# Will this change to a Trainium2 kernel pass its check?

The kernel runs 3 model parts in a row (pythia, gemma, granited) on the 8 cores of one Trainium2 chip. It is written with Tile and Bass and kept as a source tree under src/, which a build step joins into one file. The check builds it, runs it in the instruction-level simulator with the race detector on, and compares the outputs with a reference. The source before the change passes.

## The change

~~~diff
--- a/src/gemma/loads.py
+++ b/src/gemma/loads.py
@@ -20,15 +20,17 @@
         (table[:, i], L.ins[name][:, :].rearrange("(c t) e -> t c e", t=TC)[:, chunks])
         for i, name in enumerate(("cos", "sin"))
     ])
-def gate_up(L, g, rows, pace):
+def gate_up(L, g, rows, pace, part="", first=0, end=CORES, left=True):
     cols = JG * P
-    w = L.w_gu[g] = L.place(f"w_gu{g}", [P, KD, 2, cols], BF16)
+    if g not in L.w_gu:
+        L.w_gu[g] = L.place(f"w_gu{g}", [P, KD, 2, cols], BF16)
+    w = L.w_gu[g]
     srcs = [
         L.ins[name][:, g * cols : (g + 1) * cols].rearrange("(r f) c -> r f c", r=CORES)
         for name in ("w_gate", "w_up")
     ]
     moves = []
-    for r in range(0, CORES, rows):
+    for r in range(first, end, rows):
         for j in range(2):
             for m in range(2):
                 dst = w[:, : 2 * CORES, m, :].rearrange("p (r j) c -> p r j c", j=2)
@@ -36,11 +38,11 @@
                     dst[:, r : r + rows, j, :],
                     srcs[m][r : r + rows, j * P : (j + 1) * P, :].rearrange("r p c -> p r c"),
                 ))
-    for j in range(2):
-        left = 2 * P + 16 * j
+    for j in range(2) if left else ():
+        at = 2 * P + 16 * j
         for m in range(2):
-            moves.append((w[:, 2 * CORES + j, m, :], srcs[m][:, left : left + 16, :]))
-    return Load(f"gate_up{g}", w, moves, pace)
+            moves.append((w[:, 2 * CORES + j, m, :], srcs[m][:, at : at + 16, :]))
+    return Load(f"gate_up{g}{part}", w, moves, pace)
 def w_down(L, parts):
     L.w_down.update((n, L.place(f"w_down{n}", [P, MJ, 2 * DS], BF16)) for n in parts)
     src = L.ins["w_down"][:, :].rearrange("(g p i) c -> g p i c", g=NG, i=JG)
@@ -62,7 +64,8 @@
     yield L.w_o.load(stacked(L.ins["w_o"]))
     yield gains(L)
     yield gate_up(L, 0, rows=1, pace=8)
-    yield gate_up(L, 1, rows=1, pace=8)
+    yield gate_up(L, 1, rows=1, pace=8, part="a", end=CORES // 2)
+    yield gate_up(L, 1, rows=2, pace=8, first=CORES // 2, left=False)
     yield gate_up(L, 2, rows=2, pace=8)
     yield w_down(L, [0, 1, 2, 3])
 
--- a/src/gemma/oproj.py
+++ b/src/gemma/oproj.py
@@ -86,6 +86,7 @@
     L.nc.scalar.copy(L.x1t[c][:, 2 * P :], L.ps_left[c][:].rearrange("p m i -> p (m i)"))
 def step_hx(L, c):
     L.rows.gather(L.t[f"h2T{c // 2}"][:, c % 2], L.x1t[c][:], GATHER, ("x1t", c))
+    L.h2_sent = L.nc.gpsimd.nop()
 def h2_tile(L, k, first, n):
     b, j = divmod(k, 2)
     at_ = ROWS * (CORES * j + b) if k < 2 * CORES else 2 * P + ROWS * (k - 2 * CORES)
--- a/src/gemma/stage_up.py
+++ b/src/gemma/stage_up.py
@@ -61,8 +61,10 @@
     L.arena.enter("g_mid")
     L.hid = [L.place(f"hid{h}", [P, MJ, 2, TC], BF16) for h in range(2)]
 def load(L):
+    section = L.loads.until("gate_up1a")
+    L.stream.hold_section(section, L.h2_arrived, "leave the DMA engines to the exchanges of the first chunk")
     section = L.loads.until("gate_up1")
-    L.stream.hold_section(section, L.h2_arrived, "leave the DMA engines to the exchanges of the first chunk")
+    L.stream.hold_section(section, L.h2_sent, "behind the gather of the last chunk's rows")
     L.loads.until("gate_up2")
     L.loads.until("w_down3")
 def run(L):
~~~

## Review

The change splits the load gate_up1 in two and holds the second part behind a new instruction on gpsimd. How do the loads, their moves and their pace work in src/gemma/loads.py?

~~~text
$ cat -n src/gemma/loads.py | sed -n '1,80p'
1	from src.common.names import BF16, CORES, P
2	from src.common.stream import Load
3	from src.common.weights import Weight, by_partition, stacked
4	from src.gemma.config import D, DS, HD, JG, KD, MJ, NCH, NG, TC
5	def gain_a(L):
6	    L.ga_raw = L.shelf("tables").tile("ga_raw", [P, KD], BF16)
7	    return Load("gain_a", L.ga_raw, [(L.ga_raw[:], L.ins["g_a"].rearrange("(p k) -> p k", p=P))])
8	def gains(L):
9	    L.gains_raw = L.shelf("tables").tile("gains_raw", [P, 3, DS], BF16)
10	    rows = [CORES, P // CORES, DS]
11	    return Load("gains", L.gains_raw, [
12	        (L.gains_raw[:, i, :], L.ins[name][:].rearrange("(b o f) -> b o f", b=CORES, o=1).to_broadcast(rows))
13	        for i, name in enumerate(("g_a2", "g_m", "g_m2"))
14	    ])
15	def rotary_tables(L, c):
16	    n, chunks = (1, slice(0, 1)) if c == 0 else (NCH - 1, slice(1, NCH))
17	    table = L.place("rotary", [P, 2, n, P], BF16, c * 512)
18	    L.rotary.append(table)
19	    return Load(f"rotary{c}", table, [
20	        (table[:, i], L.ins[name][:, :].rearrange("(c t) e -> t c e", t=TC)[:, chunks])
21	        for i, name in enumerate(("cos", "sin"))
22	    ])
23	def gate_up(L, g, rows, pace):
24	    cols = JG * P
25	    w = L.w_gu[g] = L.place(f"w_gu{g}", [P, KD, 2, cols], BF16)
26	    srcs = [
27	        L.ins[name][:, g * cols : (g + 1) * cols].rearrange("(r f) c -> r f c", r=CORES)
28	        for name in ("w_gate", "w_up")
29	    ]
30	    moves = []
31	    for r in range(0, CORES, rows):
32	        for j in range(2):
33	            for m in range(2):
34	                dst = w[:, : 2 * CORES, m, :].rearrange("p (r j) c -> p r j c", j=2)
35	                moves.append((
36	                    dst[:, r : r + rows, j, :],
37	                    srcs[m][r : r + rows, j * P : (j + 1) * P, :].rearrange("r p c -> p r c"),
38	                ))
39	    for j in range(2):
40	        left = 2 * P + 16 * j
41	        for m in range(2):
42	            moves.append((w[:, 2 * CORES + j, m, :], srcs[m][:, left : left + 16, :]))
43	    return Load(f"gate_up{g}", w, moves, pace)
44	def w_down(L, parts):
45	    L.w_down.update((n, L.place(f"w_down{n}", [P, MJ, 2 * DS], BF16)) for n in parts)
46	    src = L.ins["w_down"][:, :].rearrange("(g p i) c -> g p i c", g=NG, i=JG)
47	    return Load(f"w_down{parts[-1]}", [L.w_down[n] for n in parts], [
48	        (L.w_down[n][:, JG * g : JG * (g + 1), :], src[g][:, :, 2 * DS * n : 2 * DS * (n + 1)])
49	        for n in parts for g in range(NG)
50	    ], pace=6)
51	def all_loads(L):
52	    yield gain_a(L)
53	    L.w_k, L.w_v = (Weight(L, name, P, ((0, KD),)) for name in ("w_k", "w_v"))
54	    L.w_q = Weight(L, "w_q", HD, ((0, KD // 2), (KD // 2, KD)))
55	    L.w_o = Weight(L, "w_o", D, ((0, 1), (1, 2)))
56	    yield L.w_k.load(by_partition(L.ins["w_k"]))
57	    yield L.w_v.load(by_partition(L.ins["w_v"]))
58	    yield rotary_tables(L, 0)
59	    for half in range(2):
60	        yield L.w_q.load(by_partition(L.ins["w_q"]), half)
61	    yield rotary_tables(L, 1)
62	    yield L.w_o.load(stacked(L.ins["w_o"]))
63	    yield gains(L)
64	    yield gate_up(L, 0, rows=1, pace=8)
65	    yield gate_up(L, 1, rows=1, pace=8)
66	    yield gate_up(L, 2, rows=2, pace=8)
67	    yield w_down(L, [0, 1, 2, 3])
~~~

The diff shows that the default left=True puts the remainder moves in part a, that ranks 4 to 7 go to the second part, and that both parts write one tile. How does src/common/stream.py order, pace and hold the sections?

~~~text
$ cat -n src/common/stream.py | sed -n '1,80p'
1	from collections import deque
2	from contextlib import contextmanager
3	from src.common.order import behind
4	LANES = 16
5	PACED = 8
6	class Load:
7	    def __init__(self, key, tiles, moves, pace=0):
8	        self.key, self.moves, self.pace = key, moves, pace
9	        self.tiles = tiles if isinstance(tiles, list) else [tiles]
10	class Stream:
11	    def __init__(self, tc):
12	        self.tc, self.nc = tc, tc.nc
13	        self.ring = deque(tc.alloc_semaphore(f"lane{n}") for n in range(LANES))
14	        self.seen = []
15	    def take(self, n):
16	        lanes = [self.ring[i] for i in range(n)]
17	        self.ring.rotate(-n)
18	        return lanes
19	    @contextmanager
20	    def section(self, name):
21	        done = {}
22	        with self.tc.tile_critical(name=name, done=done) as section:
23	            yield Section(self, done, section)
24	        self.seen.append(section)
25	    def follow(self, owner, loads):
26	        return LoadList(self, owner, loads)
27	    def load(self, queue, out, in_):
28	        self.seen.append(queue.dma_start(out=out, in_=in_).ins)
29	    def hold_section(self, section, inst, why):
30	        behind(self.tc, section, inst.ins, why)
31	class Section:
32	    def __init__(self, stream, done, critical):
33	        self.stream, self.done, self.critical = stream, done, critical
34	        self.count, self.paced, self.turn = {}, None, 0
35	    def issue(self, load):
36	        sp, last = self.stream.nc.sync, {}
37	        if load.pace:
38	            self.paced = self.paced or self.stream.take(PACED)
39	        else:
40	            (lane,) = self.stream.take(1)
41	            if lane in self.count:
42	                sp.wait_ge(lane, self.count[lane])
43	        for out, in_ in load.moves:
44	            if load.pace:
45	                lane = self.paced[self.turn % load.pace]
46	                self.turn += 1
47	            if load.pace and lane in self.count:
48	                sp.wait_ge(lane, self.count[lane])
49	            sp.dma_start(out=out, in_=in_).then_inc(lane, 16)
50	            self.count[lane] = last[lane] = self.count.get(lane, 0) + 16
51	        for lane, count in last.items():
52	            self.done.setdefault((lane, count), []).extend(load.tiles)
53	        return last
54	class LoadList:
55	    def __init__(self, stream, owner, loads):
56	        self.stream, self.owner, self.loads = stream, owner, iter(loads)
57	        self.tiles, self.sections = {}, 0
58	    def issue(self, name, loads):
59	        with self.stream.section(f"{self.owner}_{name}") as section:
60	            for load in loads:
61	                section.issue(load)
62	        self.tiles.update((load.key, load.tiles[0]) for load in loads)
63	        return section.critical
64	    def until(self, key):
65	        loads = []
66	        while not loads or loads[-1].key != key:
67	            loads.append(next(self.loads))
68	        return self.issue(key if isinstance(key, str) else "_".join(map(str, key)), loads)
69	    def some(self, n):
70	        self.sections += 1
71	        return self.issue(f"some{self.sections}", [next(self.loads) for _ in range(n)])
72	    def __getitem__(self, key):
73	        return self.tiles[key]
~~~

The diff holds the sections gate_up1a and gate_up1 in load() of stage_up.py behind L.h2_arrived and L.h2_sent. In what order does stage_up.py run the loads and the products?

~~~text
$ cat -n src/gemma/stage_up.py | sed -n '1,80p'
1	from src.common.names import ACTF, ALU, BF16, CORES, P
2	from src.common.pe import accumulate
3	from src.common.relay import relay
4	from src.gemma.config import JG, KD, MJ, TC
5	from src.gemma.oproj import h2_tile
6	def tokens(ps):
7	    return ps[:].rearrange("p c (s i) -> p c s i", s=CORES)
8	def pairs(L, m, g, i, first, n):
9	    w = L.w_gu[g][:, :, m, :].rearrange("p k (f i) -> p k i f", i=JG)
10	    return [(w[:, k, i, :], h2_tile(L, k, first, n)) for k in range(KD)]
11	def project_up(L, key, m, g, i, first, n, arrival=False):
12	    ps = L.ps_u[key, m] = L.acc([P, n, TC])
13	    every = pairs(L, m, g, i, first, n)
14	    if arrival:
15	        accumulate(L.nc, tokens(ps), every[0:1], stop=False)
16	        L.h2_arrived = L.nc.tensor.nop()
17	    accumulate(L.nc, tokens(ps), every[arrival:], start=not arrival)
18	def gelu(L, key, n):
19	    L.act[key] = L.place("act", [P, n, TC], BF16, bufs=4)
20	    L.nc.scalar.activation(L.act[key][:], L.ps_u[key, 0][:], ACTF.Gelu_apprx_tanh)
21	def multiply_up(L, key, g, i, first, n):
22	    L.nc.vector.tensor_tensor(
23	        L.hid[first // 2][:, JG * g + i, first % 2 : first % 2 + n, :], L.act[key][:],
24	        L.ps_u[key, 1][:], ALU.mult,
25	    )
26	def step_w(L, c, i):
27	    project_up(L, (c, i), 0, 0, i, c, 1, (c, i) == (0, 0))
28	def step_u(L, c, i):
29	    project_up(L, (c, i), 1, 0, i, c, 1)
30	def step_g(L, c, i):
31	    gelu(L, (c, i), 1)
32	def step_gm(L, c, i):
33	    multiply_up(L, (c, i), 0, i, c, 1)
34	FIRST = [(1, 0, i) for i in range(JG)] + [(1, 1, 0), (1, 1, 1)] + [(2, 0, i) for i in range(JG)] + [(1, 1, 2)]
35	LATER = ([(2, 1, 0), (2, 1, 1)], [(2, 1, 2)])
36	def gate_up_units(L, name, units):
37	    n = len(units)
38	    gate, up = ([L.ring(bank, [P, 2, TC]) for _ in range(min(n, 2))] for bank in ("gate", "up"))
39	    act = [L.place("act", [P, 2, TC], BF16, bufs=4) for _ in gate]
40	    def products(u):
41	        g, h, i = units[u]
42	        return [(tokens(ps[u % 2]), pairs(L, m, g, i, 2 * h, 2)) for m, ps in enumerate((gate, up))]
43	    def multiply(u):
44	        g, h, i = units[u]
45	        return L.nc.vector.tensor_tensor(L.hid[h][:, JG * g + i], act[u % 2][:], up[u % 2][:], ALU.mult)
46	    def tiles(pe, acted, multiplied):
47	        done = {(pe, 2 * n): [*gate, *up], (acted, n): [*gate, *act], (multiplied, n): [*up, *act]}
48	        weights = {g: u + 1 for u, (g, _, _) in enumerate(units)}
49	        halves = {h: u + 1 for u, (_, h, _) in enumerate(units)}
50	        for g, u in weights.items():
51	            done.setdefault((pe, 2 * u), []).append(L.w_gu[g])
52	        for h, u in halves.items():
53	            done.setdefault((pe, 2 * u), []).append(L.t[f"h2T{h}"])
54	            done.setdefault((multiplied, u), []).append(L.hid[h])
55	        return done
56	    relay(
57	        L.tc, name, n, products, tiles=tiles, dve=multiply,
58	        act=lambda u: L.nc.scalar.activation(act[u % 2][:], gate[u % 2][:], ACTF.Gelu_apprx_tanh),
59	    )
60	def enter_mid(L):
61	    L.arena.enter("g_mid")
62	    L.hid = [L.place(f"hid{h}", [P, MJ, 2, TC], BF16) for h in range(2)]
63	def load(L):
64	    section = L.loads.until("gate_up1")
65	    L.stream.hold_section(section, L.h2_arrived, "leave the DMA engines to the exchanges of the first chunk")
66	    L.loads.until("gate_up2")
67	    L.loads.until("w_down3")
68	def run(L):
69	    with L.nc.named_scope("up1"):
70	        gate_up_units(L, "gate_up", FIRST)
71	def run_later(L, n):
72	    gate_up_units(L, f"gate_up{n}", LATER[n - 1])
~~~

The diff puts a nop on gpsimd after the gather in step_hx, and the calling order is unknown so far. Which scripts order step_hx, step_w, load and the stage entries, and which code uses sync?

~~~text
$ grep -rnE '"hx|hx\b|step_w|stage_up|enter_mid|arena\.enter|nc\.sync|def behind|g_up|gpsimd\.(nop|dma)' src
src/pythia/stage_out.py:24:            L.stream.load(nc.sync, xs[:, tiles, at : at + c], x[:, tiles, cols])
src/pythia/stage_out.py:26:                L.stream.load(nc.sync, bs[:, n, at : at + c], ins[name][cols].partition_broadcast(P))
src/schedule.py:5:from src.gemma import stage_up as gemma_up
src/schedule.py:15:STAGES = "p_norm p_attn p_up p_out g_attn g_mid g_up g_down g_rows".split()
src/schedule.py:23:    enter = program.arena.enter
src/schedule.py:42:    enter("g_up")
src/gemma/plan.py:23:    "h2T0": area(127.5, 9, "g_attn", "g_up"),
src/gemma/plan.py:33:    "w_gu1": area(77.5, 27, "g_up"),
src/gemma/plan.py:34:    "w_gu2": area(27, 27, "g_up", "g_rows"),
src/gemma/plan.py:35:    "w_down0": area(0, 10.25, "g_up", "r0c"),
src/gemma/plan.py:36:    "w_down1": area(10.25, 10.25, "g_up", "r1c"),
src/gemma/plan.py:37:    "w_down2": area(107, 10.25, "g_up", "r1d"),
src/gemma/plan.py:38:    "w_down3": area(117.25, 10.25, "g_up", "r1d"),
src/gemma/plan.py:47:    "acc": banks(0, 4, "p_out", "g_up"),
src/gemma/plan.py:48:    "turned": banks(4, 2, "p_out", "g_up"),
src/gemma/plan.py:49:    "short": banks(6, 2, "p_out", "g_up"),
src/gemma/plan.py:50:    "gate": banks(6, 2, "g_up", "g_rows"),
src/gemma/plan.py:51:    "up": banks(4, 2, "g_up", "g_rows"),
src/gemma/stage_attention.py:4:from src.gemma import stage_up as up
src/gemma/stage_attention.py:16:    "rd": oproj.step_rd, "h": oproj.step_h, "th2": oproj.step_th2, "he": oproj.step_he, "hx": oproj.step_hx,
src/gemma/stage_attention.py:17:    "w": up.step_w, "u": up.step_u, "g": up.step_g, "gm": up.step_gm,
src/gemma/stage_attention.py:18:    "add_one_to_gains": add_one_to_gains, "take_x_rows": take_x_rows, "mid": up.enter_mid,
src/gemma/stage_down.py:7:from src.gemma.stage_up import run_later
src/gemma/stage_down.py:55:    L.arena.enter("g_rows")
src/gemma/stage_up.py:26:def step_w(L, c, i):
src/gemma/stage_up.py:60:def enter_mid(L):
src/gemma/stage_up.py:61:    L.arena.enter("g_mid")
src/gemma/oproj.py:87:def step_hx(L, c):
src/common/handover.py:12:        return (queue or self.nc.sync).dma_start(out=self.out[where], in_=in_, **cond)
src/common/stream.py:36:        sp, last = self.stream.nc.sync, {}
src/common/order.py:18:def behind(tc, later, earlier, why):
src/common/exchange.py:95:    def behind_arrival(self, reader):
src/granited/layer.py:16:        self.sent = self.nc.gpsimd.nop()
src/granited/plan.py:9:    "table32": area(151.5, 0.75, "g_up", "r2e"),
src/granited/plan.py:10:    "consts": area(72, 5, "g_up", "r2e"),
src/granited/plan.py:13:    "products": banks(4, 4, "g_up", "r2e"),
src/granited/plan.py:18:    "g_up": ((0, "k0 58.5 k1 54 kv 63 q0 67.5 v0 147.5 v1 20.5 o0 161.5 o1 165.5 gu0 174.5 gu1 182.5 gu2 190.5"),),
src/granited/loads.py:42:            quiet = stage == "g_up" or stage != "g_down" and key in QUIET[l].split()
src/granited/stage_decoder.py:43:        stages = {f"r{l}{part}": (lambda stage: lambda: L.arena.enter(stage))(f"r{l}{part}") for part in "abcde"}
src/granited/stage_decoder.py:46:            "go": lambda: wait_behind(L, L.nc.sync, L.sent),
(42 lines in all)
~~~

stream.py imports behind from src/common/order.py, and hold_section calls it with the section and the instruction. What edge does it make?

~~~text
$ cat -n src/common/order.py | sed -n '1,70p'
1	from contextlib import nullcontext
2	from concourse import mybir
3	def run_script(script, table, *args, bulk=iter(()), nc=None):
4	    for word in script.split():
5	        if word.isdigit():
6	            for _ in range(int(word)):
7	                next(bulk, None)
8	            continue
9	        cut = next(n for n in (len(word) - 1, len(word) - 2, len(word)) if word[:n] in table)
10	        name, digits = word[:cut], word[cut:]
11	        numbers = [int(digits)] if digits.startswith("-") else map(int, digits)
12	        with nc.named_scope(word) if nc else nullcontext():
13	            table[name](*args, *numbers)
14	    for _ in bulk:
15	        pass
16	def no_dep(tc, later, earlier, why):
17	    tc.declare_no_dep(later, earlier, reason=why)
18	def behind(tc, later, earlier, why):
19	    tc.add_manual_dep(
20	        later, earlier.name, mybir.DependencyInfo(mybir.DependencyClass.Sync, mybir.DependencyReason.DATA), reason=why
21	    )
22	def see_all(tc, engine, done):
23	    nop = engine.nop()
24	    for ins in done:
25	        behind(tc, nop.ins, ins, "wait here, not at the exit")
~~~

order.py shows that behind adds a Sync edge from the later section onto the earlier instruction. In what order does src/schedule.py call the stages and loads of the gemma layer?

~~~text
$ cat -n src/schedule.py | sed -n '1,80p'
1	from src.common.arena import area
2	from src.common.program import Layer
3	from src.gemma import stage_attention as gemma_attention
4	from src.gemma import stage_down as gemma_down
5	from src.gemma import stage_up as gemma_up
6	from src.gemma.layer import Gemma
7	from src.gemma.tables import spread_gain_a
8	from src.granited import stage_decoder as decoder
9	from src.granited.layer import Granited
10	from src.pythia import stage_attention as pythia_attention
11	from src.pythia import stage_norm as pythia_norm
12	from src.pythia import stage_out as pythia_out
13	from src.pythia.config import NT
14	from src.pythia.plan import WINDOWS
15	STAGES = "p_norm p_attn p_up p_out g_attn g_mid g_up g_down g_rows".split()
16	STAGES += [f"r{l}{part}" for l in range(3) for part in "abcde"]
17	SHARED = {
18	    "consts": area(206.75, 1, "p_norm", "r2e"),
19	    "y0": area(77.5, 20, "p_out", "g_attn"),
20	    "y1": area(54, 4.5, "g_rows", "r0a"),
21	}
22	def run(program):
23	    enter = program.arena.enter
24	    pythia, gemma, granited = Layer(program, "pythia", WINDOWS), Gemma(program), Granited(program)
25	    pythia_norm.run(pythia)
26	    enter("p_attn")
27	    pythia_attention.run(pythia)
28	    enter("p_up")
29	    pythia_attention.run_up(pythia)
30	    enter("p_out")
31	    pythia_out.load_residual(pythia)
32	    gemma.load_early()
33	    pythia_out.begin(pythia)
34	    first = gemma_attention.first_steps(gemma, pythia.y)
35	    for i in range(NT):
36	        pythia_out.run_tile(pythia, i, first)
37	        if i == 0:
38	            spread_gain_a(gemma)
39	            gemma.build_early()
40	    enter("g_attn")
41	    gemma_attention.run(gemma)
42	    enter("g_up")
43	    gemma_up.load(gemma)
44	    granited.load_early()
45	    gemma_up.run(gemma)
46	    enter("g_down")
47	    gemma_down.begin(gemma)
48	    granited.build_early()
49	    decoder.run(granited, gemma_down.Beside(gemma))
~~~

The schedule grep pointed to stage_attention.py line 16 for hx. In what script order do hx and w stand, and which one is last?

~~~text
$ cat -n src/gemma/stage_attention.py | sed -n '1,80p'
1	from src.common.names import BF16, P
2	from src.common.order import run_script
3	from src.gemma import attention, oproj, qkv
4	from src.gemma import stage_up as up
5	from src.gemma.config import NCH, TC
6	from src.gemma.tables import add_one_to_gains, alloc_rows, take_x_rows
7	TABLE = {
8	    "sq": qkv.step_sq, "rs": qkv.step_rs, "rp": qkv.step_rp, "tx": qkv.step_tx, "xe": qkv.step_xe, "k": qkv.step_k,
9	    "v": qkv.step_v, "kve": qkv.step_kve, "kvx": qkv.step_kvx, "rk": qkv.step_rk, "qa": qkv.step_qa,
10	    "q": qkv.step_q, "rq": qkv.step_rq, "tk": qkv.step_tk, "tq": qkv.step_tq, "ke": qkv.step_ke, "qe": qkv.step_qe,
11	    "s": attention.step_s, "th": attention.step_th, "mm": attention.step_mm, "ex": attention.step_ex,
12	    "pn": attention.step_pn, "tp": attention.step_tp, "pe": attention.step_pe, "a": attention.step_a,
13	    "me": attention.step_me, "o": oproj.step_o, "od": oproj.step_od, "oc": oproj.step_oc, "px": oproj.step_px,
14	    "ap": oproj.step_ap, "ya": oproj.step_ya, "yg": oproj.step_yg, "ts": oproj.step_ts, "ra": oproj.step_ra,
15	    "rb": oproj.step_rb, "x1": oproj.step_x1, "yc": oproj.step_yc, "tz": oproj.step_tz, "rc": oproj.step_rc,
16	    "rd": oproj.step_rd, "h": oproj.step_h, "th2": oproj.step_th2, "he": oproj.step_he, "hx": oproj.step_hx,
17	    "w": up.step_w, "u": up.step_u, "g": up.step_g, "gm": up.step_gm,
18	    "add_one_to_gains": add_one_to_gains, "take_x_rows": take_x_rows, "mid": up.enter_mid,
19	    "rows": lambda L: L.open_window("rows"),
20	    "warm": lambda L, n: L.consts.warm_up(L.acc([P, 512]), n), "settle": lambda L: L.exchange.settle(1),
21	}
22	STEPS = """
23	sq0 rs0 rp0 kve0 kvx0 settle tx10 sq1 tx11 xe10 xe11 tx12 rs1
24	xe12 rp1 q0 k1 v1 rq0 qa1 kve1 rk0 kvx1 take_x_rows rows sq2 tx20 tx21 xe20 tx22 q1 xe22 xe21 tq0 tk0 qe0 qa2 ke0
25	rq1 s0 k2 th0 mm0 ex0 tx30 sq3 v2 pn0 rs2 xe30 rp2 tp0 tx31 q2 xe31 pe0 rs3 rk1 kve2 a0 tx32
26	kvx2 me0 tq1 o00 qe1 o01 od00 o02 oc01 o03 od02 tk1 oc03 o04 ke1 o05 xe32 px00 rp3 o06 oc05 s1
27	od06 o07 th1 od04 k3 oc07 mm1 px01 ex1 v3 pn1 rq2 qa3 kve3 kvx3 add_one_to_gains rk2 tq2 tp1 q3 pe1 qe2 tk2 a1
28	ke2 rq3 me1 s2 o10 th2 o11 ap0 oc11 mm2 od10 ex2 tq3 o12 o13 ya0 od12 qe3 pn2 ts0 oc13 yg0 o14
29	o15 ra0 tp2 rk3 rb0 oc15 o16 o17 px10 oc17 x10 pe2 tk3 od14 yc0 a2 od16 me2 tz0 ke3 px11 o20 rc0
30	s3 rd0 od20 o21 o22 h0 oc21 o23 th3 o24 th20 mm3 o25 warm4 he0 od24 ex3 hx0 pn3 tp3 o26 pe3 warm2 od26 oc23
31	o27 oc25 a3 oc27 ap1 me3 px21 o30 ya1 o31 oc31 ts1 o32 warm3 ra1 yg1 o33 rb1 od22 oc33 x11 px20 o34
32	o35 od30 yc1 od32 tz1 px30 mid w00 rc1 rd1 h1 g00 oc35 th21 u00 he1 hx1 o36 od36 ap2 ya2 ts2 o37 ra2
33	gm00 w01 rb2 oc37 od34 yg2 px31 x12 yc2 tz2 u01 rc2 rd2 h2 w02 th22 g02 w10 he2 hx2 ap3 g10 g01
34	gm01 u10 ya3 ts3 w11 ra3 yg3 rb3 x13 u11 yc3 g11 tz3 u02 rc3 rd3 h3 w12 gm02 gm10 th23 w20 he3
35	hx3 u20 g20 w21 gm20 u21 g21 g12 w22 gm21 u12 g22 u22 gm22 gm12 w30 gm11 u30 w31 u31 g31 w32
36	gm31 u32 g32 g30 gm30 gm32
37	"""
38	def first_steps(L, y0):
39	    L.x = y0
40	    step = lambda do: lambda *numbers: do(L, *numbers)
41	    steps = {name: step(TABLE[name]) for name in ("tx", "xe", "k", "v", "qa")}
42	    return {**steps, "exp": lambda: L.nc.scalar.preload_act_table_set("exp_and_others")}
43	def run(L):
44	    alloc_rows(L)
45	    L.qT = L.place("qT", [P, 2, NCH, TC], BF16)
46	    L.kT = L.place("kT", [P, 2, NCH, TC], BF16)
47	    L.kv_mine = L.place("kv_mine", [P, NCH, 2, TC], BF16)
48	    L.loads.until("gate_up0")
49	    run_script(STEPS, TABLE, L, nc=L.nc)
~~~

The script at lines 22 to 36 has hx3 last of the hx steps, before g_up, so h2_sent is the nop after hx3. In stream.py each section is a tile_critical with a done map, and the lane counts start at zero in every section. Which doc pages describe tile_critical and done?

~~~text
$ grep -rnE 'tile_critical|done=|`done`' docs
(library or docs, not printed)
~~~

The grep pointed to docs/trainium-docs/programming-models/02-tile.md, lines 118 to 160, and said that values count from the entry of the section. What are the exact rules for two sections that write one tile or share a semaphore?

~~~text
$ cat -n docs/trainium-docs/programming-models/02-tile.md | sed -n '116,175p'
(library or docs, not printed)
~~~

02-tile.md says that counts run from the entry, an increment waits for the previous section's count, and a done section may be given a Sync edge. The schedule grep named src/common/exchange.py with behind_arrival at line 95. Which engine sends, and what does the gather wait for?

~~~text
$ cat -n src/common/exchange.py | sed -n '30,109p'
30	            self.wait_sent(0)
31	    def settle_key(self, key):
32	        for i in reversed(range(len(self.sent))):
33	            if self.sent[i][4] == key:
34	                self.wait_sent(i)
35	    def wait_sent(self, i):
36	        window, slot, n, source, _ = self.sent.pop(i)
37	        window.cc.wait_inc(slot, n, acquire_for_writing=[source], block_collective=True)
38	        window.free_sent.append(slot)
39	class Window:
40	    def __init__(self, exchange, name, buffers, slots, counted, wait):
41	        self.exchange, self.counted = exchange, counted
42	        every = [b[:] for b in buffers]
43	        sems = RING if exchange.windows == 1 else slots
44	        self.block = exchange.tc.collective(replica_groups=GROUP, sems=sems, shared_outs=every, stream=name)
45	        self.cc = self.block.__enter__()
46	        self.free, self.free_sent = list(self.cc.sems)[-slots:], []
47	        if wait:
48	            self.cc.wait_entry_barrier(synchronizes=every)
49	            self.close()
50	    def close(self):
51	        if self.block:
52	            self.block.__exit__(None, None, None)
53	            self.block = None
54	    def slot(self):
55	        return self.free.pop(0)
56	    def sent_slot(self):
57	        if not self.counted:
58	            return None
59	        self.exchange.settle(IN_FLIGHT - 1)
60	        return self.free_sent.pop() if self.free_sent else self.slot()
61	    def gather(self, out, in_, pattern, key=None, **sizes):
62	        self._broadcast("repeat", out, in_, pattern, key, sizes)
63	    def scatter(self, out, in_, pattern, key=None, **sizes):
64	        self._broadcast("rearrange", out, in_, pattern, key, sizes)
65	    def _broadcast(self, form, out, in_, pattern, key, sizes):
66	        sent, recv = self.sent_slot(), self.slot()
67	        inc = self.cc.remote_dma_broadcast_einops(
68	            out, in_, remote_sem=recv, local_sem=sent, sizes=sizes or None, **{form: pattern}
69	        )
70	        self.close()
71	        self.exchange.seen.append(self.cc.wait_inc(recv, inc, acquire=[out]).ins)
72	        if self.counted:
73	            n = self.exchange.nc.gpsimd.remote_dma_broadcast_local_sem_inc
74	            self.exchange.sent.append((self, sent, n, in_, key))
75	        else:
76	            self.exchange.seen.append(self.cc.last_trigger.ins)
77	    def send(self, moves_of, engines, out, source, arrivals, key=None):
78	        sent, recv = self.sent_slot(), self.slot()
79	        ends = set()
80	        for arm in self.exchange.tc.SwitchCoreId([ENG.Pool], n=128):
81	            rank = arm.logical % CORES
82	            moves = moves_of(rank)
83	            self.cc.remote_dma_fused(transfers_to(arm, moves, recv.sem, engines), local_sem=sent)
84	            ends.add(len(moves) * engines)
85	            if arrivals(rank):
86	                self.cc.wait_inc(recv, arrivals(rank), acquire=[out])
87	        (end,) = ends
88	        self.exchange.sent.append((self, sent, end, source, key))
89	    def to_pair(self, halves, mine, key=None):
90	        self.send(lambda rank: [
91	            (peer, halves[:, rank % 2], mine) for peer in (rank & ~1, rank | 1)
92	        ], DMA_ENGINES // 2, halves, mine, lambda rank: DMA_ENGINES, key)
93	    def take_own(self, out, source, parts, parts_of):
94	        self.send(lambda rank: [(rank, *part) for part in parts_of(rank)], 1, out, source, lambda rank: parts)
95	    def behind_arrival(self, reader):
96	        for signal in self.cc.barrier_signals:
97	            no_dep(self.exchange.tc, reader.ins, signal, "the arrival comes after the entry barrier")
98	def transfers_to(arm, moves, sem, engines):
99	    me = arm.pa.phys
100	    first = arm.logical - arm.logical % CORES
101	    routed = []
102	    for rank, dst, src in moves:
103	        phys = logical_to_physical_core_id(first + rank, arm.node_id_4 & 1, trn_type="TRN2")
104	        routed.append((bin(get_dma_mask_from_physical(me, phys)).count("1"), rank, phys, dst, src))
105	    taken, transfers = 0, []
106	    for _, _, phys, dst, src in sorted(routed, key=lambda r: r[:2]):
107	        free = get_dma_mask_from_physical(me, phys) & ~taken
108	        mask = sum(1 << e for e in [e for e in range(DMA_ENGINES) if free >> e & 1][:engines])
109	        taken |= mask
~~~

stage_up.py imports relay from src/common/relay.py and gives it the products and the done tiles. In what order does the relay of the up stage read the weights on tensor, and does its body hold a wait of its own for w_gu1?

~~~text
$ cat -n src/common/relay.py | sed -n '1,30p'
1	from src.common.pe import accumulate
2	def relay(tc, name, n, products, act, dve=None, tiles=lambda pe, acted, multiplied: {}):
3	    nc = tc.nc
4	    pe, acted, multiplied = (tc.alloc_semaphore(f"{name}_{e}") if e else None for e in ("pe", "act", dve and "dve"))
5	    readers = (acted, multiplied) if dve else (acted,)
6	    m = len(readers)
7	    with tc.tile_critical(name=name, done=tiles(pe, acted, multiplied)):
8	        for u in range(n):
9	            for (bank, pairs), reader in zip(products(u), readers):
10	                if u >= 2:
11	                    nc.tensor.wait_ge(reader, u - 1)
12	                accumulate(nc, bank, pairs).then_inc(pe, 1)
13	        for u in range(n):
14	            nc.scalar.wait_ge(pe, m * u + 1)
15	            if dve and u >= 2:
16	                nc.scalar.wait_ge(multiplied, u - 1)
17	            act(u).then_inc(acted, 1)
18	        for u in range(n if dve else 0):
19	            nc.vector.wait_ge(acted, u + 1)
20	            nc.vector.wait_ge(pe, m * u + 2)
21	            dve(u).then_inc(multiplied, 1)
~~~

exchange.py lines 70 and 71 show that the gather closes its block and then calls wait_inc on the arrivals with acquire=[out]. Which settles and slot limits stand ahead of hx3 in exchange.py?

~~~text
$ cat -n src/common/exchange.py | sed -n '1,31p'
1	from typing import NamedTuple
2	import concourse.bass as bass
3	from concourse.libnrt import PhysicalAddress, get_dma_mask_from_physical, logical_to_physical_core_id
4	from src.common.names import CORES, ENG, GROUP
5	from src.common.order import no_dep
6	GATHER = "R p f -> S p R f"
7	SCATTER = "R p S f -> S p R f"
8	RING = 64
9	IN_FLIGHT = 6
10	DMA_ENGINES = 16
11	class Spec(NamedTuple):
12	    buffers: dict
13	    arrivals: int
14	    counted: bool = False
15	    wait: bool = False
16	    @property
17	    def slots(self):
18	        return self.arrivals + (IN_FLIGHT if self.counted else 0)
19	class Exchange:
20	    def __init__(self, tc):
21	        self.tc, self.nc = tc, tc.nc
22	        self.sent = []
23	        self.seen = []
24	        self.windows = 0
25	    def open(self, name, buffers, slots, counted=False, wait=False):
26	        self.windows += 1
27	        return Window(self, name, buffers, slots, counted, wait)
28	    def settle(self, left=0):
29	        while len(self.sent) > left:
30	            self.wait_sent(0)
31	    def settle_key(self, key):
~~~

relay.py lines 7 to 12 wait on no lane, so the weights' order rests on done; exchange.py lines 28 to 30 show that settles wait on sends, not on loads. Does the check agree with a pass?

## Verdict

1. The change loads w_gu1 in two sections and holds the second behind h2_sent, the gpsimd nop after hx3, instead of h2_arrived on tensor.
2. Coverage: part a moves ranks 0 to 3 and all four remainders; the second moves ranks 4 to 7 by r=4 and r=6 with rows=2. The guard in gate_up keeps one tile, so no byte stays unread or is placed twice.
3. Readers: the relay (relay.py 7 to 12) has no wait on a lane. Both sections list w_gu1 under every lane used (stream.py 51, 52), and 02-tile.md says that Tile waits for listed values. That it keeps both writers of one tile is likely, not read in its code.
4. Lanes: part a has 16+4=20 moves on 8 lanes, the second 8 moves on the other 8. gate_up2 takes the first 8 again. Counts run from entry and an increment waits for the previous section's count, so no wait is met by a wrong increment.
5. Deadlock weighs most: sync now stands behind gpsimd. STEPS line 35 has hx3 before load in schedule.py line 43, and its gather needs sends traced earlier. The gather's settle waits on sends. No printed line makes it wait for a later load, so no cycle closes. Tile's scheduling of the nop was not read and stays open, weighed as small.

Forecast: passes.

## The check

~~~text
tile_stack_pythia_gemma_granited.py: 50 modules, 2476 lines
Relative error of output 0 in the simulator: 3.907e-03
Relative error of output 1 in the simulator: 6.517e-03
Relative error of output 2 in the simulator: 7.707e-03
1 passed
~~~

## What the pass rests on

The run agreed with the forecast: 1 passed, with relative errors of 3.907e-03, 6.517e-03 and 7.707e-03. It does not show why. Does the safety of w_gu1 rest on its listing under each of the eight lanes of the second section, stream.py lines 51 and 52?

The section gate_up1 lists w_gu1 under each of its eight lanes, one DMA per lane. The relay of gate_up reads the tile on tensor and has no wait of its own on a lane, so its wait for these eight writes comes from that list. With the tile listed under the first lane alone, the reader waits for one DMA of eight. The other seven writes are then unordered with the matmuls, and the kernel should fail with a data race on w_gu1.

~~~diff
--- a/src/common/stream.py
+++ b/src/common/stream.py
@@ -49,7 +49,8 @@
             sp.dma_start(out=out, in_=in_).then_inc(lane, 16)
             self.count[lane] = last[lane] = self.count.get(lane, 0) + 16
         for lane, count in last.items():
-            self.done.setdefault((lane, count), []).extend(load.tiles)
+            listed = load.key != "gate_up1" or lane is self.paced[0]
+            self.done.setdefault((lane, count), []).extend(load.tiles if listed else [])
         return last
 class LoadList:
     def __init__(self, stream, owner, loads):
~~~

Data race: the race detector should report a RaceCondition between a DMA write of w_gu1 on sync's queue and a matmul of the relay gate_up on tensor.

~~~text
tile_stack_pythia_gemma_granited.py: 50 modules, 2477 lines
E   concourse.bass_interp.WorkerRaceCondition: Worker process crashed during simulation: 1 (exit code 1), 2 (exit code 1), 3 (exit code 1), 4 (exit code 1), 5 (exit code 1), 6 (exit code 1), 7 (exit code 1), 8 (exit code 1)
E   Worker 1 raised bass_rust.RaceCondition: Single-core race (core 0)
E   READ(gemma_w_gu1_0_5774) without proper synchronization with prior op WRITE(gemma_w_gu1_0_5774) that updates lane11 to 112, but this READ only waited on lane11 >= 96. The prior op is SDMA packets on HWDGE queue of SP (qSPDynamicHW) engines 0,1,2,3,4,5,6,7,8,9,10,11,12,13,14,15 (#131 on engine 0).
E   Prior Instruction I-5821 :  SP DMACopy wait:S[lane11]>=96 out=[dt.bfloat16@gemma_w_gu1_0_5774_set+6912:[[13824, 128], [1536, 2], [1, 384]]] in=[dt.bfloat16@gemma_w_gate_set+1474944:[[1152, 128], [331776, 2], [1, 384]]] queue=qSPDynamicHW mode=Copy oob_is_err=True cce_op=AluOpType.bypass single_packet=False ant_dge_precooked=True  update:S[lane11]+=16 layer=timed_kernel
E   Current Instruction I-6012 :  PE Matmult out=[dt.float32@gemma_gate_0_5995_set:[[256, 128], [1, 256]]] in=[dt.bfloat16@gemma_h2T0_0_3777_set+192:[[4608, 128], [288, 16], [1, 16]], dt.bfloat16@gemma_w_gu1_0_5774_set+6912:[[13824, 128], [3, 128]]] start_tensor_calc=False stop_tensor_calc=False tile_size=(128, 128) tile_position=(0, 0)  layer=timed_kernel/up1
E   Prior WRITE AP: PhysicalAccessPattern(ap=[[13824, 128], [1536, 2], [1, 384]], offset=6912, dtype=dt.bfloat16, dynamic_ap_info=None, memref='gemma_w_gu1_0_5774', memsetref='gemma_w_gu1_0_5774_set', shape_register=None, bass_ap=None)
E   Current READ AP: PhysicalAccessPattern(ap=[[13824, 128], [3, 128]], offset=6912, dtype=dt.bfloat16, dynamic_ap_info=None, memref='gemma_w_gu1_0_5774', memsetref='gemma_w_gu1_0_5774_set', shape_register=None, bass_ap=None)
E   Shadow view of prior WRITE:2611
E   Shadow view of current READ:2719
E   Prior Instruction Traceback:
E     File "test_sim_stack_pythia_gemma_granited.py", line 1161, in test_tile_stack_pythia_gemma_granited
E       _rtest()
E     File "test_sim_stack_pythia_gemma_granited.py", line 867, in test_tile_stack_pythia_gemma_granited
E       _ret = tile_stack_pythia_gemma_granited_kernel(tc, ins, outs)
E     File "src/main.py:15, in tile_stack_pythia_gemma_granited_kernel
E       schedule__run(program)
E     File "src/schedule.py:43, in schedule__run
E       gemma_stage_up__load(gemma)
E     File "src/gemma/stage_up.py:66, in gemma_stage_up__load
E       section = L.loads.until("gate_up1")
E     File "src/common/stream.py:69, in until
E       return self.issue(key if isinstance(key, str) else "_".join(map(str, key)), loads)
E     File "src/common/stream.py:62, in issue
E       section.issue(load)
E     File "src/common/stream.py:49, in issue
E       sp.dma_start(out=out, in_=in_).then_inc(lane, 16)
E   Current Instruction Traceback:
E     File "test_sim_stack_pythia_gemma_granited.py", line 1161, in test_tile_stack_pythia_gemma_granited
E       _rtest()
E     File "test_sim_stack_pythia_gemma_granited.py", line 867, in test_tile_stack_pythia_gemma_granited
E       _ret = tile_stack_pythia_gemma_granited_kernel(tc, ins, outs)
E     File "src/main.py:15, in tile_stack_pythia_gemma_granited_kernel
E       schedule__run(program)
E     File "src/schedule.py:45, in schedule__run
E       gemma_stage_up__run(gemma)
E     File "src/gemma/stage_up.py:72, in gemma_stage_up__run
E       gemma_stage_up__gate_up_units(L, "gate_up", gemma_stage_up__FIRST)
E     File "src/gemma/stage_up.py:56, in gemma_stage_up__gate_up_units
E       common_relay__relay(
E     File "src/common/relay.py:12, in common_relay__relay
...
E     File "src/common/pe.py:8, in common_pe__products
E       yield nc.tensor.matmul(out, lhsT=lhsT, rhs=rhs, start=start and first, stop=stop and last)
E   caused by RuntimeError: in instruction I-6012: OpDebugInfo(OpDebugInfoData { op_name: None, tensorizer_id: None, filename: Some("tile_stack_pythia_gemma_granited.py"), lineno: Some(623), bass_funcname: Some("common_pe__products"), kernel_name: Some("test_tile_stack_pythia_gemma_granited:timed_kernel/up1"), 
E   (The other workers' errors are in this exception's `raised`, and on stderr.)
1 failed
~~~

## Why

In the changed kernel two sections write w_gu1: gate_up1a moves ranks 0 to 3 and the remainders, gate_up1 ranks 4 to 7. src/common/stream.py, lines 51 and 52, lists the tile in done= under each lane its load uses; src/common/relay.py names no lane. That kernel passed. With gate_up1's listing cut to its first lane, the race detector raised RaceCondition: a PE matmul read w_gu1 having waited only for lane11 >= 96, while an SP DMA of that section raises lane11 to 112. The runs isolate neither the hold behind h2_sent nor gate_up1a's listing. In these runs, reads of w_gu1 held where each loading section listed the tile under all its lanes, and raced where one listed it under one lane of eight.

Read before the verdict: src/gemma/loads.py:1-80, src/common/stream.py:1-80, src/gemma/stage_up.py:1-80, src/common/order.py:1-70, src/schedule.py:1-80, src/gemma/stage_attention.py:1-80, docs/trainium-docs/programming-models/02-tile.md:116-175, src/common/exchange.py:30-109, src/common/relay.py:1-30, src/common/exchange.py:1-31.
